# Will this change to a Trainium2 kernel pass its check?

The kernel runs 3 model parts in a row (stable3, qwenmoe, mobilellm) on the 8 cores of one Trainium2 chip. It is written with Tile and Bass and kept as a source tree under src/, which a build step joins into one file. The check builds it, runs it in the instruction-level simulator with the race detector on, and compares the outputs with a reference. The source before the change passes.

## The change

~~~diff
--- a/src/mobilellm/config.py
+++ b/src/mobilellm/config.py
@@ -31,7 +31,8 @@
     out = []
     for name in ("gate", "up"):
         src = ins[f"mobilellm_w_{name}"].rearrange("(k p) n -> p k n", p=128)
-        out.append(Load(f"mo_{name}", [128, TILES, 384], lambda t, src=src: [(t[:], src)]))
+        w3 = ins[f"mobilellm_w_{name}"].rearrange("(r f) n -> r f n", f=144)[:, 128:144]
+        out.append(Load(f"mo_{name}", [128, TILES, 384], lambda t, src=src, w3=w3: [(t[:, 0:8], src[:, 0:8]), (t[:, 8, :], w3)]))
     wd = ins["mobilellm_w_down"].rearrange("(k p) n -> p k n", p=128)
     return out + [Load("mo_down", [128, HID, D], lambda t: [(t[:], wd)])]
 
~~~

## Review

The diff splits the Load of mo_gate and mo_up in src/mobilellm/config.py into two pieces, and the second places rows 128 to 143 of each 144-row group into slot 8 of the tile. This look asks what TILES, HID and D are, how Load is defined or imported there, and what surrounds the hunk.

~~~text
$ cat -n src/mobilellm/config.py | sed -n '1,60p'
1	from src.common.stream import Load
2	D, MINE = 1152, 144
3	SEQ, GROUPS, HEADS, E = 6, 6, 3, 64
4	PAIRS = SEQ * GROUPS // 2
5	PITCH = 134
6	KEYS = 193
7	NEW = 96
8	TILES = 9
9	HID = 3
10	ROWS_MINE = [(0, 128), (128, 16)]
11	PROJECT = (0, 1, 2, 3, 4)
12	XT, SQ = 7, 6
13	KEY_FLIP = (5, 6)
14	def loads_project(ins):
15	    def pieces(t):
16	        out = []
17	        for i, (first, rows) in enumerate(ROWS_MINE):
18	            at = 0
19	            for name, width in (("q", D), ("k", 384), ("v", 384)):
20	                out.append((t[:rows, i, at:at + width], ins[f"mobilellm_w_{name}"][first:first + rows, :]))
21	                at += width
22	        return out
23	    return [Load("mo_qkv", [128, 2, 1920], pieces)]
24	def loads_past(ins, name):
25	    src = ins[f"mobilellm_{name}_past"].rearrange("b g (p h) e -> p (b g) (h e)", h=2)
26	    return [Load(f"mo_{name}", [96, 36, 128], lambda t: [(t[:], src)])]
27	def loads_out(ins):
28	    src = ins["mobilellm_w_o"].rearrange("(k p) n -> p k n", p=128)
29	    return [Load(f"mo_o{m}", [128, 3, D], lambda t, m=m: [(t[:], src[:, 3 * m:3 * m + 3])]) for m in range(3)]
30	def loads_mlp(ins):
31	    out = []
32	    for name in ("gate", "up"):
33	        src = ins[f"mobilellm_w_{name}"].rearrange("(k p) n -> p k n", p=128)
34	        out.append(Load(f"mo_{name}", [128, TILES, 384], lambda t, src=src: [(t[:], src)]))
35	    wd = ins["mobilellm_w_down"].rearrange("(k p) n -> p k n", p=128)
36	    return out + [Load("mo_down", [128, HID, D], lambda t: [(t[:], wd)])]
~~~

Lines 2, 8 and 9 give D 1152, TILES 9, HID 3; the import on line 1 names src.common.stream for Load. Old slot k held rows 128k to 128k+127; new slot 8 holds other rows, as a three-axis source against a two-axis tile slice. Hazards: wrong rows against the activation, shape refusal, unwritten partitions, load waits. Which lines name loads_mlp, mo_gate, mo_up, or Load?

~~~text
$ grep -rnE 'loads_mlp|mo_gate|mo_up|mo_\{|class Load|Load\(|\.pieces|MINE\b|XT\b' src
src/qwenmoe/config.py:21:                out.append(Load(f"qw_{name}{e}{h}", [128, 2, J * F], lambda t, src=src: [(t[:], src)]))
src/qwenmoe/config.py:29:        out.append(Load(f"qw_down_{part}{e}", [128, 3, end - first],
src/stable3/config.py:17:            out.append(Load(f"st_{name}{c}", [128, J * F], lambda t, w=w: [(t[:], w)]))
src/stable3/config.py:21:        out.append(Load(f"st_down{d}", [128, PER_LOAD, MAIN], lambda t, src=src: [(t[:], src)]))
src/stable3/config.py:22:    out.append(Load("st_down3", [96, 1, MAIN], lambda t: [(t[:, 0, :], wd[768:864, 0:MAIN])]))
src/stable3/rest.py:8:    return [Load("st_rest", [128, 7, 512], lambda t: [(t[:, 0:6, :], src), (t[:96, 6, :], wd[768:864, MAIN:])])]
src/mobilellm/config.py:2:D, MINE = 1152, 144
src/mobilellm/config.py:10:ROWS_MINE = [(0, 128), (128, 16)]
src/mobilellm/config.py:12:XT, SQ = 7, 6
src/mobilellm/config.py:17:        for i, (first, rows) in enumerate(ROWS_MINE):
src/mobilellm/config.py:23:    return [Load("mo_qkv", [128, 2, 1920], pieces)]
src/mobilellm/config.py:26:    return [Load(f"mo_{name}", [96, 36, 128], lambda t: [(t[:], src)])]
src/mobilellm/config.py:29:    return [Load(f"mo_o{m}", [128, 3, D], lambda t, m=m: [(t[:], src[:, 3 * m:3 * m + 3])]) for m in range(3)]
src/mobilellm/config.py:30:def loads_mlp(ins):
src/mobilellm/config.py:34:        out.append(Load(f"mo_{name}", [128, TILES, 384], lambda t, src=src: [(t[:], src)]))
src/mobilellm/config.py:36:    return out + [Load("mo_down", [128, HID, D], lambda t: [(t[:], wd)])]
src/mobilellm/mlp.py:12:            w = stream.wait(nc.tensor, f"mo_{name}")
src/mobilellm/mlp.py:17:            stream.free(mm, f"mo_{name}")
src/mobilellm/mlp.py:18:        freed.wait(nc.scalar, stream.count_of("mo_gate"))
src/mobilellm/mlp.py:21:        freed.wait(nc.vector, stream.count_of("mo_up"))
src/mobilellm/mlp.py:43:        stream.name_tensors(sec, "mo_gate", "mo_down")
src/mobilellm/project.py:3:from src.mobilellm.config import MINE, PROJECT, ROWS_MINE, SQ, XT
src/mobilellm/project.py:9:        for i, (first, rows) in enumerate(ROWS_MINE):
src/mobilellm/project.py:11:                mm = nc.tensor.matmul(mem.bank[XT][:rows, 64 * i:64 * i + 48], lhsT=got[:, r, first:first + rows], rhs=kit.c16["ident"][:48, 0:48],
src/mobilellm/project.py:16:        for i, (first, rows) in enumerate(ROWS_MINE):
src/mobilellm/project.py:17:            copied = nc.vector.tensor_copy(out=xt[:rows, i, :], in_=mem.bank[XT][:rows, 64 * i:64 * i + 48])
src/mobilellm/project.py:19:        for i, (first, rows) in enumerate(ROWS_MINE):
src/mobilellm/project.py:22:        for i, (first, rows) in enumerate(ROWS_MINE):
src/mobilellm/project.py:29:            for i, (first, rows) in enumerate(ROWS_MINE):
src/mobilellm/project.py:38:        for i, (first, rows) in enumerate(ROWS_MINE):
src/mobilellm/project.py:55:            for b in (*PROJECT, SQ, XT):
src/schedule.py:10:from src.mobilellm.config import MINE
src/schedule.py:20:            + mobilellm_config.loads_out(ins) + mobilellm_config.loads_mlp(ins) + qwenmoe_config.loads_down(ins, "b", qwenmoe_config.B)
src/schedule.py:45:        x.features_to_owners(mem["gotf"], mem["part_a"], MINE)
src/common/stream.py:7:class Load:
src/common/stream.py:36:            ld.line, ld.dmas = self.lines[i % SEMS], ld.pieces(ld.tensor)
~~~

The list shows Load in src/common/stream.py at line 7 and the readers of mo_gate and mo_up in src/mobilellm/mlp.py at lines 12 to 21; loads_mlp is defined at src/mobilellm/config.py line 30 and called at src/schedule.py line 20. Those lines did not show how the row order is consumed. This look asks which activation slot and partitions the matmuls on slot 8 use.

~~~text
$ cat -n src/mobilellm/mlp.py | sed -n '1,60p'
1	from src.common.kit import ACT, ALU
2	from src.common.lines import section
3	from src.mobilellm.config import HID, SEQ, TILES
4	GATE, UP, DOWN = 0, 1, (2, 4)
5	SPLIT = 5
6	def run(kit):
7	    nc, mem, stream = kit.nc, kit.mem, kit.stream
8	    pe, act, dve, freed = (kit.lines[n] for n in ("pe", "act", "dve", "freed"))
9	    h = mem["h4_all"][:].rearrange("p r (k t) -> p k r t", t=SEQ)
10	    with section(kit, "mo_mlp") as sec:
11	        for name, b in (("gate", GATE), ("up", UP)):
12	            w = stream.wait(nc.tensor, f"mo_{name}")
13	            for m in range(HID):
14	                for k in range(TILES):
15	                    mm = nc.tensor.matmul(mem.bank[b][:, 48 * m:48 * m + 48], lhsT=w[:, k, 128 * m:128 * m + 128], rhs=h[:, k],
16	                                          start=k == 0, stop=k == TILES - 1)
17	            stream.free(mm, f"mo_{name}")
18	        freed.wait(nc.scalar, stream.count_of("mo_gate"))
19	        silu = act.inc(nc.scalar.activation(out=mem["silu4"][:], in_=mem.bank[GATE][:, 0:144], func=ACT.Silu))
20	        act.wait(nc.vector, silu)
21	        freed.wait(nc.vector, stream.count_of("mo_up"))
22	        hid = dve.inc(nc.vector.tensor_tensor(out=mem["hid4"][:].rearrange("p m t -> p (m t)"), in0=mem["silu4"][:], in1=mem.bank[UP][:, 0:144], op=ALU.mult))
23	        w = stream.wait(nc.tensor, "mo_down")
24	        dve.wait(nc.tensor, hid)
25	        for k in range(TILES):
26	            b, at = (DOWN[0], 48 * k) if k < SPLIT else (DOWN[1], 48 * (k - SPLIT))
27	            for m in range(HID):
28	                mm = nc.tensor.matmul(mem.bank[b][:, at:at + 48], lhsT=w[:, m, 128 * k:128 * k + 128], rhs=mem["hid4"][:, m, :], start=m == 0, stop=m == HID - 1)
29	            if k == SPLIT - 1:
30	                first = pe.inc(mm)
31	        stream.free(mm, "mo_down")
32	        part = mem["part4"][:].rearrange("p (s t k) -> p k s t", s=8, t=SEQ)
33	        pe.wait(nc.vector, first)
34	        a = dve.inc(nc.vector.tensor_copy(out=part[:, 0:SPLIT], in_=mem.bank[DOWN[0]][:, 0:48 * SPLIT].rearrange("p (k s t) -> p k s t", k=SPLIT, s=8)))
35	        freed.wait(nc.scalar, stream.count_of("mo_down"))
36	        rest = TILES - SPLIT
37	        c = act.inc(nc.scalar.copy(out=part[:, SPLIT:], in_=mem.bank[DOWN[1]][:, 0:48 * rest].rearrange("p (k s t) -> p k s t", k=rest, s=8)))
38	        for line, count in ((dve, a), (act, c)):
39	            for name in ("h4_all", "silu4", "hid4", "part4"):
40	                sec.ends(line, count, mem[name])
41	            for b in (GATE, UP, *DOWN):
42	                sec.ends(line, count, mem.bank[b])
43	        stream.name_tensors(sec, "mo_gate", "mo_down")
~~~

The earlier list showed Load at line 7 of src/common/stream.py and ld.dmas taken from ld.pieces at line 36, but not how the pieces are issued. A second piece per Load adds a DMA, so this look asks whether the semaphore count and the queue follow the number of pieces.

~~~text
$ cat -n src/common/stream.py | sed -n '1,80p'
1	from dataclasses import dataclass, field
2	from src.common.arena import RING, size_of
3	from src.common.kit import BF16
4	from src.common.lines import Line
5	SEMS = 16
6	@dataclass
7	class Load:
8	    name: str
9	    shape: list
10	    pieces: object
11	    tensor: object = None
12	    ready: int = 0
13	    line: object = None
14	    after: int = -1
15	    dmas: list = field(default_factory=list)
16	class Stream:
17	    def __init__(self, kit, loads):
18	        self.kit, self.loads, self.issued, self.released = kit, loads, 0, 0
19	        self.by_name = {ld.name: ld for ld in loads}
20	        self.lines = [Line(kit.tc, f"load{i}") for i in range(SEMS)]
21	        for line in self.lines:
22	            kit.lines[line.name] = line
23	        self.freed = kit.lines["freed"] = Line(kit.tc, "freed")
24	        self.plan()
25	    def plan(self):
26	        at, spans, counts = 0, [], [0] * SEMS
27	        for i, ld in enumerate(self.loads):
28	            n = size_of(ld.shape, BF16)
29	            if at + n > RING:
30	                at = 0
31	            ld.tensor = self.kit.mem.put(f"w{i}", ld.shape, BF16, self.kit.mem.ring_at + at)
32	            over = [k for k, (a, b) in enumerate(spans) if a < at + n and at < b]
33	            ld.after = max([i - SEMS] + over)
34	            spans.append((at, at + n))
35	            at += n
36	            ld.line, ld.dmas = self.lines[i % SEMS], ld.pieces(ld.tensor)
37	            counts[i % SEMS] += 16 * len(ld.dmas)
38	            ld.ready = counts[i % SEMS]
39	        for i in range(1, len(self.loads)):
40	            self.loads[i].after = max(self.loads[i].after, self.loads[i - 1].after)
41	    def issue(self, upto, hold=None):
42	        sync = self.kit.nc.sync
43	        if hold:
44	            hold[0].wait(sync, hold[1])
45	        last = self.loads.index(self.by_name[upto])
46	        while self.issued <= last:
47	            ld = self.loads[self.issued]
48	            if ld.after >= 0:
49	                self.freed.wait(sync, ld.after + 1)
50	            for dst, src in ld.dmas:
51	                count = ld.line.inc(sync.dma_start(out=dst, in_=src), 16)
52	            assert count == ld.ready
53	            self.issued += 1
54	    def wait(self, engine, name):
55	        ld = self.by_name[name]
56	        ld.line.wait(engine, ld.ready)
57	        return ld.tensor
58	    def free(self, inst, name):
59	        assert self.loads[self.released].name == name, (name, self.loads[self.released].name)
60	        self.released += 1
61	        self.freed.inc(inst)
62	    def count_of(self, name):
63	        return self.loads.index(self.by_name[name]) + 1
64	    def name_tensors(self, sec, first, last):
65	        a, b = (self.loads.index(self.by_name[n]) for n in (first, last))
66	        for i in range(a, b + 1):
67	            ld = self.loads[i]
68	            if i < self.released:
69	                sec.ends(self.freed, i + 1, ld.tensor)
70	            elif i < self.issued:
71	                sec.ends(ld.line, ld.ready, ld.tensor)
~~~

mlp.py line 15 contracts slot k of the weight with h[:, k] of h4_all, so the order of features in h4_all decides. stream.py lines 37 and 51 count 16 per piece and line 47 on issue in order, so the added DMA enters the count. Next: who writes h4_all and what feeds it?

~~~text
$ grep -rnE 'h4_all|"h4"|h4_own|h4\b|h4_' src
src/mobilellm/mlp.py:9:    h = mem["h4_all"][:].rearrange("p r (k t) -> p k r t", t=SEQ)
src/mobilellm/mlp.py:39:            for name in ("h4_all", "silu4", "hid4", "part4"):
src/mobilellm/out.py:34:        done = dve.inc(nc.vector.tensor_tensor(out=mem["h4"][:].rearrange("p (k t) -> p t k", t=SEQ), in0=mem["xg4"][:].rearrange("p (t k) -> p t k", t=SEQ),
src/mobilellm/out.py:36:        for name in ("mt", "x2", "xt_own", "sq4", "stat", "xg4", "gm", "r4", "h4", "minus_half", "tab32"):
src/schedule.py:53:    with Exchange(kit, mem["h4_all"]) as x:
src/schedule.py:59:        x.slots_to_all(mem["h4_all"], mem["h4"])
src/common/arena.py:14:    "r4": ([128, 6], F32), "h4": ([128, 54], BF16), "h4_all": ([128, 8, 54], BF16), "silu4": ([128, 144], F32), "hid4": ([128, 3, 48], BF16),
~~~

h4 is written at src/mobilellm/out.py line 34 from xg4 and goes to h4_all at src/schedule.py line 59; arena.py line 14 gives h4 54 columns, which fits 9 slots of 6 tokens. The list did not show which feature each partition and slot holds. This look asks how xg4 gets its rows and slots.

~~~text
$ cat -n src/mobilellm/out.py | sed -n '1,60p'
1	from src.common.kit import ALU, AX
2	from src.common.lines import section
3	from src.mobilellm.config import D, SEQ, TILES
4	OUT, SUM = 3, 6
5	def run(kit):
6	    nc, mem, stream = kit.nc, kit.mem, kit.stream
7	    pe, dve, pool, freed = (kit.lines[n] for n in ("pe", "dve", "pool", "freed"))
8	    x2, st = mem["x2"], mem["stat"]
9	    with section(kit, "mo_out") as sec:
10	        ps = mem.bank[OUT]
11	        for m in range(3):
12	            w = stream.wait(nc.tensor, f"mo_o{m}")
13	            for h in range(3):
14	                for k in range(TILES):
15	                    mm = nc.tensor.matmul(ps[:, k:54:TILES], lhsT=w[:, h, 128 * k:128 * k + 128], rhs=mem["mt"][:, 3 * m + h, :],
16	                                          start=m == h == k == 0, stop=m == h == 2, skip_group_check=True)
17	            stream.free(mm, f"mo_o{m}")
18	        freed.wait(nc.vector, stream.count_of("mo_o2"))
19	        added = dve.inc(nc.vector.tensor_tensor(out=x2[:], in0=ps[:, 0:54], in1=mem["xt_own"][:], op=ALU.add))
20	        dve.wait(nc.vector, added)
21	        dve.wait(nc.vector, dve.inc(nc.vector.tensor_tensor(out=mem["sq4"][:], in0=x2[:], in1=x2[:], op=ALU.mult)))
22	        summed = dve.inc(nc.vector.tensor_reduce(out=st[:, 50:56], in_=mem["sq4"][:].rearrange("p (t k) -> p t k", t=SEQ), axis=AX.X, op=ALU.add))
23	        gained = nc.vector.tensor_tensor(out=mem["xg4"][:].rearrange("p (t k) -> p t k", t=SEQ), in0=x2[:].rearrange("p (t k) -> p t k", t=SEQ),
24	                                         in1=mem["gm"][:].rearrange("p (o k) -> p o k", o=1).broadcast_to([128, SEQ, TILES]), op=ALU.mult)
25	        gained = dve.inc(gained)
26	        dve.wait(nc.tensor, summed)
27	        total = pe.inc(nc.tensor.matmul(mem.bank[SUM][:, 0:6], lhsT=kit.c32["ones"], rhs=st[:, 50:56], start=True, stop=True))
28	        pe.wait(nc.vector, total)
29	        var = dve.inc(nc.vector.tensor_scalar(out=st[:, 56:62], in0=mem.bank[SUM][:, 0:6], scalar1=1.0 / D, scalar2=1e-6, op0=ALU.mult, op1=ALU.add))
30	        dve.wait(nc.gpsimd, var)
31	        rstd = pool.inc(nc.gpsimd.tensor_tensor(out=mem["r4"][:], in0=st[:, 56:62], in1=mem["minus_half"][:, 0:6], op=ALU.pow))
32	        pool.wait(nc.vector, rstd)
33	        dve.wait(nc.vector, gained)
34	        done = dve.inc(nc.vector.tensor_tensor(out=mem["h4"][:].rearrange("p (k t) -> p t k", t=SEQ), in0=mem["xg4"][:].rearrange("p (t k) -> p t k", t=SEQ),
35	                                               in1=mem["r4"][:].rearrange("p (t o) -> p t o", o=1).broadcast_to([128, SEQ, TILES]), op=ALU.mult))
36	        for name in ("mt", "x2", "xt_own", "sq4", "stat", "xg4", "gm", "r4", "h4", "minus_half", "tab32"):
37	            sec.ends(dve, done, mem[name])
38	        for b in (OUT, SUM):
39	            sec.ends(dve, done, mem.bank[b])
40	        stream.name_tensors(sec, "mo_o0", "mo_o2")
~~~

The earlier list placed features_to_owners with MINE at src/schedule.py line 45 and slots_to_all for h4 at line 59. It did not show what stands around them. This look asks whether a feature redistribution runs between out.py and the MLP.

~~~text
$ cat -n src/schedule.py | sed -n '14,74p'
14	from src.stable3 import config as stable3_config
15	from src.stable3 import layer as stable3
16	from src.stable3 import rest as stable3_rest
17	def loads(ins):
18	    return (stable3_config.loads(ins) + qwenmoe_config.loads_in(ins) + qwenmoe_config.loads_down(ins, "a", qwenmoe_config.A)
19	            + mobilellm_config.loads_project(ins) + mobilellm_config.loads_past(ins, "k") + mobilellm_config.loads_past(ins, "v")
20	            + mobilellm_config.loads_out(ins) + mobilellm_config.loads_mlp(ins) + qwenmoe_config.loads_down(ins, "b", qwenmoe_config.B)
21	            + stable3_rest.loads(ins))
22	def run(tc, ins, outs):
23	    kit = Kit(tc, ins, outs)
24	    mem = kit.mem = Arena(kit.nc)
25	    kit.lines = {name: Line(tc, name) for name in ("xin", "tab", "vin", "small", "place", "pe", "act", "dve", "pool")}
26	    with mem.stack, tc.manual_schedule(engines={EngineType.Pool, EngineType.SP}):
27	        kit.stream = Stream(kit, loads(ins))
28	        consts.embed(kit)
29	        first_layer(kit, mem)
30	        second_layer(kit, mem)
31	        third_layer(kit, mem)
32	def first_layer(kit, mem):
33	    with Exchange(kit, mem["got1"]) as x:
34	        stable3.run(kit, "qw_gate01")
35	        x.rows_to_owners(mem["got1"], mem["part1"])
36	def second_layer(kit, mem):
37	    with Exchange(kit, mem["ht2"]) as x:
38	        vectors.spread(kit)
39	        head.run(kit, "qw_up00")
40	        x.slots_to_all(mem["ht2"], mem["h2t"])
41	    with Exchange(kit, mem["out0"]) as x:
42	        x.to_rank0(row_pieces(mem["out0"], mem["y0"], 4, 512))
43	    with Exchange(kit, mem["gotf"]) as x:
44	        qwenmoe.run(kit, "mo_qkv")
45	        x.features_to_owners(mem["gotf"], mem["part_a"], MINE)
46	def third_layer(kit, mem):
47	    nc, outs = kit.nc, kit.outs
48	    with Exchange(kit, mem["gq"]) as x:
49	        project.run(kit, "mo_v")
50	        x.sequences_to_owners(mem["gq"], mem["pq"])
51	    with Exchange(kit, mem["got_a"]) as x:
52	        x.rows_to_owners(mem["got_a"], mem["part_a"])
53	    with Exchange(kit, mem["h4_all"]) as x:
54	        keys.run(kit)
55	        attend.run(kit, "st_rest")
56	        outputs.rows_a(kit)
57	        residual.run(kit)
58	        out.run(kit)
59	        x.slots_to_all(mem["h4_all"], mem["h4"])
60	    with Exchange(kit, mem["got4"]) as x:
61	        mlp.run(kit)
62	        x.slots_to_owners(mem["got4"], mem["part4"])
63	    with Exchange(kit, mem["got_o"]) as x:
64	        qwenmoe.rest(kit)
65	        stable3_rest.run(kit)
66	        x.rows_to_owners(mem["got_o"], mem["part_o"])
67	    with Exchange(kit, mem["out2"]) as x:
68	        finish.run(kit)
69	        x.to_rank0([(lambda r: mem["out2"][:, r, :], mem["y2"][:])])
70	    nc.sync.dma_start(out=outs[2].rearrange("(r t) (k p) -> (t k) r p", t=6, p=128), in_=mem["out2"][:])
71	    with Exchange(kit, mem["out0"], mem["out1"]) as x:
72	        outputs.rows_rest(kit)
73	        x.to_rank0(row_pieces(mem["out1"], mem["y1a"], 3, 384) + row_pieces(mem["out1"], mem["y1b"], 2, 448, 1152)
74	                   + row_pieces(mem["out0"], mem["y0r"], 1, 512, 2048))
~~~

out.py line 15 puts w_o columns 128k to 128k+127 in column k, and lines 19 to 35 keep that slot order; slots_to_all at schedule.py line 59 follows. Slot 8 so pairs with features 1024 to 1151, not yet checked in the exchange. The new source has three axes and the destination two: where does lib define dma_start and its shape checks?

~~~text
$ grep -rnE 'def dma_start\b|def dma_start\(|same_shape|shapes? (must|mismatch)|assert .*(out|in_|dst|src)\.shape|num_elements|size mismatch|elements.*(out|in_)' lib/concourse
(library or docs, not printed)
~~~

The rows read did not show whether the exchange or the residual reorders features. This look asks how slots_to_all copies the h4 slots and how xt_own and gm are loaded, since a reordering there could make the 144-row grouping right.

~~~text
$ grep -rnE 'def slots_to_all|def _|slots_to_all|"xt_own"|"gm"|mobilellm_.*rearrange|mobilellm_x|mobilellm_.*gamma|mobilellm_.*norm' src
src/mobilellm/config.py:25:    src = ins[f"mobilellm_{name}_past"].rearrange("b g (p h) e -> p (b g) (h e)", h=2)
src/mobilellm/config.py:28:    src = ins["mobilellm_w_o"].rearrange("(k p) n -> p k n", p=128)
src/mobilellm/config.py:33:        src = ins[f"mobilellm_w_{name}"].rearrange("(k p) n -> p k n", p=128)
src/mobilellm/config.py:35:    wd = ins["mobilellm_w_down"].rearrange("(k p) n -> p k n", p=128)
src/mobilellm/out.py:19:        added = dve.inc(nc.vector.tensor_tensor(out=x2[:], in0=ps[:, 0:54], in1=mem["xt_own"][:], op=ALU.add))
src/mobilellm/out.py:24:                                         in1=mem["gm"][:].rearrange("p (o k) -> p o k", o=1).broadcast_to([128, SEQ, TILES]), op=ALU.mult)
src/mobilellm/out.py:36:        for name in ("mt", "x2", "xt_own", "sq4", "stat", "xg4", "gm", "r4", "h4", "minus_half", "tab32"):
src/mobilellm/residual.py:13:        dst = mem["xt_own"][:].rearrange("p (t c j) -> p j c t", t=SEQ, c=3)
src/mobilellm/residual.py:17:        for name in ("y1a", "xt_own", "tab16"):
src/schedule.py:40:        x.slots_to_all(mem["ht2"], mem["h2t"])
src/schedule.py:59:        x.slots_to_all(mem["h4_all"], mem["h4"])
src/common/kit.py:11:    def __init__(self, tc, ins, outs):
src/common/arena.py:11:    "gm": ([128, 9], F32), "qk": ([128, 384], BF16), "v_new": ([32, 384], BF16), "qt": ([128, 3, 4, 6], BF16),
src/common/arena.py:13:    "mt": ([128, 9, 6], BF16), "xt_own": ([128, 54], BF16), "x2": ([128, 54], F32), "sq4": ([128, 54], F32), "xg4": ([128, 54], F32),
src/common/arena.py:36:    def __init__(self, nc):
src/common/arena.py:54:    def __getitem__(self, name):
src/common/lines.py:3:    def __init__(self, tc, name):
src/common/lines.py:15:    def __init__(self):
src/common/stream.py:17:    def __init__(self, kit, loads):
src/common/vectors.py:10:        (rows[0:9, 512:640], ins["mobilellm_g_m"].rearrange("(k p) -> k p", p=128)),
src/common/vectors.py:11:        (rows[0:1, 640:784], ins["mobilellm_g_a"].rearrange("(o f) -> o f", o=1)),
src/common/vectors.py:47:        nc.vector.tensor_copy(out=mem["gm"][:], in_=bank[TURN][:, 66:75])
src/common/vectors.py:55:            for name in ("rows", "gates_in", "gain2", "turn", "turn_parts", "ga", "gm", "gates", "place", "place32", "tab16", "tab32"):
src/common/exchange.py:7:    def __init__(self, kit, *tensors):
src/common/exchange.py:11:    def __enter__(self):
src/common/exchange.py:15:    def __exit__(self, *what):
src/common/exchange.py:31:    def slots_to_all(self, dst, src):
src/build.py:44:    def __init__(self, name):
~~~

The grep pointed to dma_start in lib/concourse/bass_primitives_rust.pyi at line 401 and in lib/concourse/tile.py at line 923; it did not show the shape check. On order, vectors.py line 10 loads the gain as 128k plus p. This look asks whether the primitive states that destination and source must have equal shapes or only equal element counts.

~~~text
$ cat -n lib/concourse/bass_primitives_rust.pyi | sed -n '396,455p'
(library or docs, not printed)
~~~

The grep over src listed slots_to_all at src/common/exchange.py line 31 without its body. This look asks whether it copies h4 to each core's h4_all with partitions and slots in place, or moves rows 128 to 143 of each core's group into slot 8.

~~~text
$ cat -n src/common/exchange.py | sed -n '1,60p'
1	import concourse.bass as bass
2	from concourse.engine_type import EngineType
3	from concourse.replica_groups import get_cc_xor_peer_info
4	from src.common.kit import CORES, F32
5	ALL = [list(range(CORES))]
6	class Exchange:
7	    def __init__(self, kit, *tensors):
8	        self.kit, self.tensors = kit, tensors
9	        kit.exchanges = getattr(kit, "exchanges", 0) + 1
10	        self.opened = kit.tc.collective(replica_groups=ALL, shared_outs=[t[:] for t in tensors], sems=1, stream=f"x{kit.exchanges}")
11	    def __enter__(self):
12	        self.cc = self.opened.__enter__()
13	        (self.came,) = self.cc.sems
14	        return self
15	    def __exit__(self, *what):
16	        return self.opened.__exit__(*what)
17	    def broadcast(self, dst, src, **pattern):
18	        return self.cc.remote_dma_broadcast_einops(dst, src, remote_sem=self.came, **pattern)
19	    def expect(self, count):
20	        self.cc.wait_inc(self.came, count, acquire=[t[:] for t in self.tensors])
21	    def rows_to_owners(self, dst, src):
22	        n = 0
23	        for half in range(2):
24	            rows = slice(48 * half, 48 * half + 48)
25	            n += self.broadcast(dst[rows, :], src[rows, :], rearrange="R (S t) n -> S (R t) n", sizes={"t": 6})
26	        self.expect(n)
27	    def features_to_owners(self, dst, src, width):
28	        self.expect(self.broadcast(dst[:], src[0:48, :], rearrange="R q (S n) -> S q R n", sizes={"n": width}))
29	    def sequences_to_owners(self, dst, src):
30	        self.expect(self.broadcast(dst[:].bitcast(F32), src[:].bitcast(F32), rearrange="R (S t) n -> S (R t) n", sizes={"t": 6}))
31	    def slots_to_all(self, dst, src):
32	        flat = src[:] if len(src.shape) == 2 else src[:].rearrange("p k t -> p (k t)")
33	        self.expect(self.broadcast(dst[:], flat, repeat="R p f -> S p R f"))
34	    def slots_to_owners(self, dst, src):
35	        self.expect(self.broadcast(dst[:], src[:], rearrange="R p (S f) -> S p R f", sizes={"S": 8}))
36	    def to_rank0(self, pieces):
37	        for arm in self.kit.tc.SwitchCoreId([EngineType.Pool], n=128):
38	            rank = arm.logical % CORES
39	            peer = get_cc_xor_peer_info(arm.logical, rank, node_id_4=arm.node_id_4)
40	            to = {"rid": peer.peer_routing_id, "pnc": peer.peer_pid, "write_sem": self.came.sem}
41	            moves = [([bass.Src(src)], [bass.Dst(place(rank), **to)]) for place, src in pieces]
42	            self.cc.remote_dma_fused([bass.RemoteDMATransfer(pieces=moves, dma_engine_mask=peer.peer_dma_mask)])
43	            if rank == 0:
44	                come = [get_cc_xor_peer_info(arm.logical + r, r, node_id_4=arm.node_id_4).peer_dma_mask for r in range(CORES)]
45	                self.expect(sum(bin(m).count("1") for m in come))
46	def row_pieces(out, src, blocks, width, first=0):
47	    def place(half, n):
48	        return lambda r: out[48 * half + 6 * r:48 * half + 6 * r + 6, first + width * n:first + width * n + width]
49	    return [(place(half, n), src[32 * n + 6 * half:32 * n + 6 * half + 6, 0:width]) for n in range(blocks) for half in range(2)]
~~~

The stub gives no shape rule for dma_start, so that stays open. exchange.py line 33 sends h4 as partition p to slot R with the columns unchanged, so no row moves between slots. This look asks whether the docs say that a DMA accepts equal element counts in different shapes, which separates refused from wrong values.

~~~text
$ grep -rnE '(dma|DMA).*(shape|element count|same number|elements|reshape|dims)|(shape|same number of elements).*(dma|DMA)' docs
(library or docs, not printed)
~~~

The docs lines did not show a shape rule for a DMA, so refusal stays open. The read lines fix the feature order: out.py line 15, exchange.py line 33 and mlp.py line 15 keep 128k plus p, and the diff puts other rows in slot 8. The question for the run is whether the outputs differ from the reference.

## Verdict

1. The change loads mo_gate and mo_up in two pieces. Slots 0 to 7 keep rows 128k+p. Slot 8, formerly rows 1024+p, now takes rows 144r+128+f at partition 16r+f, for r 0 to 7 and f 0 to 15.
2. Semaphore count: stream.py line 37 adds 16 per piece, line 51 increments by 16 per DMA, line 52 asserts equality and line 56 waits for ready. The wait covers both pieces; closed.
3. Memory and overwrite: the tile shape is unchanged, so stream.py lines 28 to 34 place it as before, and line 49 waits on freed before either piece. Slots 0 to 8 and 8 x 16 = 128 partitions are all written, so no unwritten read follows.
4. Shape: the new source is [8, 16, 384], the destination [128, 384]. The stub and docs lines read state no rule on this. Refusal remains open; equal element counts are likely accepted.
5. Row order, the weightiest risk: out.py line 15 puts w_o columns 128k+p at partition p of column k, lines 19 to 35 keep that, vectors.py line 10 loads the gain in the same order, and exchange.py line 33 moves no rows. The order of xt_own in residual.py was not read. mlp.py line 15 multiplies slot 8 by h[:, 8], features 1024+16r+f. Those equal 144r+128+f only if 128r = 896, r = 7. Partitions 0 to 111 therefore pair features with the wrong weight rows, in gate and up alike. The likely result is wrong values.

Forecast: wrong values.

## The check

~~~text
tile_stack_stable3_qwenmoe_mobilellm.py: 30 modules, 1286 lines
Relative error of output 0 in the simulator: 3.066e-03
Relative error of output 1 in the simulator: 4.716e-03
Relative error of output 2 in the simulator: 2.366e-01
E   AssertionError: relative error 2.366233e-01 > 2e-2 in output 2
E   assert 0.23662326975934006 < 0.02
1 failed
~~~

## Finding the cause

The run answered that outputs differ: output 2 has relative error 2.366e-01 while outputs 0 and 1 stay at 3.066e-03 and 4.716e-03, so the shapes were accepted. The order of xt_own, listed in src/mobilellm/residual.py line 13, was left unread. This look asks which feature each partition and column of xt_own holds.

~~~text
$ cat -n src/mobilellm/residual.py | sed -n '1,25p'
1	from src.common.kit import BF16
2	from src.common.lines import section
3	from src.mobilellm.config import SEQ
4	BANK = 5
5	def run(kit):
6	    nc, mem, pe, dve = kit.nc, kit.mem, kit.lines["pe"], kit.lines["dve"]
7	    with section(kit, "mo_residual") as sec:
8	        ps = mem.bank[BANK][:].bitcast(BF16)
9	        for j in range(3):
10	            op = nc.tensor.transpose(ps[:, 96 * j:96 * j + 96], mem["y1a"][:, 128 * j:128 * j + 128], kit.c16["ident"][:96, 0:96])
11	        pe.wait(nc.vector, pe.inc(op))
12	        src = ps[:, 0:288].rearrange("p (j c t) -> p j c t", j=3, c=3)
13	        dst = mem["xt_own"][:].rearrange("p (t c j) -> p j c t", t=SEQ, c=3)
14	        for j in range(3):
15	            done = nc.vector.tensor_copy(out=dst[:, j], in_=src[:, j, :, 0:SEQ])
16	        done = dve.inc(done)
17	        for name in ("y1a", "xt_own", "tab16"):
18	            sec.ends(dve, done, mem[name])
19	        sec.ends(dve, done, mem.bank[BANK])
~~~

residual.py lines 10 to 15 put column block j of each 384-wide chunk c at slot 3c plus j, which fits the order 128k plus p if chunk c starts at feature 384c, as row_pieces with width 384 at schedule.py line 73 indicates. The patch gives slot 8 rows 1024 to 1151; the question is whether output 2 then agrees.

The message names output 2 with relative error 2.366233e-01 against a limit of 2e-2; outputs 0 and 1 agree with the reference. The added w3 line in src/mobilellm/config.py reads row 144r+128+f into partition 16r+f of slot 8 of mo_gate and mo_up. mlp.py line 15 contracts slot 8 with h[:, 8], and out.py line 15 with exchange.py line 33 leaves feature 1024+16r+f at that partition. The two agree only for r = 7, where 144 x 7 + 128 = 1136 = 1024 + 16 x 7. The other 112 partitions multiply the wrong weight rows. Slot 8 also repeats 112 rows that slots 0 to 7 hold, while rows 1024 to 1135 are in no slot of the tile.

~~~diff
--- a/src/mobilellm/config.py
+++ b/src/mobilellm/config.py
@@ -31,7 +31,7 @@
     out = []
     for name in ("gate", "up"):
         src = ins[f"mobilellm_w_{name}"].rearrange("(k p) n -> p k n", p=128)
-        w3 = ins[f"mobilellm_w_{name}"].rearrange("(r f) n -> r f n", f=144)[:, 128:144]
+        w3 = ins[f"mobilellm_w_{name}"][1024:1152, :]
         out.append(Load(f"mo_{name}", [128, TILES, 384], lambda t, src=src, w3=w3: [(t[:, 0:8], src[:, 0:8]), (t[:, 8, :], w3)]))
     wd = ins["mobilellm_w_down"].rearrange("(k p) n -> p k n", p=128)
     return out + [Load("mo_down", [128, HID, D], lambda t: [(t[:], wd)])]
~~~

The check likely passes: slot 8 again holds rows 1024 to 1151 in the order of h[:, 8], the load stays in two pieces, and the count of 16 per piece is unchanged. Output 2 should fall below the limit of 2e-2, and outputs 0 and 1 should stay as they were.

~~~text
tile_stack_stable3_qwenmoe_mobilellm.py: 30 modules, 1286 lines
Relative error of output 0 in the simulator: 3.066e-03
Relative error of output 1 in the simulator: 4.716e-03
Relative error of output 2 in the simulator: 6.282e-03
1 passed
~~~

## Why

In src/mobilellm/config.py the w3 line put row 144r+128+f of the gate and up weights at partition 16r+f of slot 8 in mo_gate and mo_up. Line 15 of mlp.py contracts that slot with h[:, 8], which holds feature 1024+16r+f there. The two agree only for r = 7, so 112 of the 128 partitions used wrong rows. Output 2 had relative error 2.366e-01; with w3 alone changed to rows 1024 to 1151, still in two pieces, it had 6.282e-03 and the check passed. The runs do not separate gate from up.

In these runs, slot 8 filled in the feature order of h[:, 8] held, and slot 8 filled from the last 16 rows of each 144-row group failed.

Read before the verdict: src/mobilellm/config.py:1-60, src/mobilellm/mlp.py:1-60, src/common/stream.py:1-80, src/mobilellm/out.py:1-60, src/schedule.py:14-74, lib/concourse/bass_primitives_rust.pyi:396-455, src/common/exchange.py:1-60.
